# Will this change to a Trainium2 kernel pass its check?

The kernel runs 3 model parts in a row (dino, conformer, roberta) on the 8 cores of one Trainium2 chip. It is written with Tile and Bass and kept as a source tree under src/, which a build step joins into one file. The check builds it, runs it in the instruction-level simulator with the race detector on, and compares the outputs with a reference. The source before the change passes.

## The change

~~~diff
--- a/src/dino/attention.py
+++ b/src/dino/attention.py
@@ -61,9 +61,9 @@
     return [acc_group(k, b, 0, n, k.mix[:, i : i + n, 2, :], 2 * NT + i) for b, (i, n) in zip(HEAD2_BANKS, parts)]
 def attention(k):
     score_tiles(k)
+    k.exchange.sent("sent", [k.h])
     exact_attention(k)
     section(k)
-    k.exchange.sent("sent", [k.h])
     k.exchange.all_to_all("mixA", k.gotA[:], k.mixA[:], "R p (S t) -> S p R t")
     k.exchange.all_to_all("mixB", k.gotB[0:E], k.mixB[:], "R p (S t) -> S p R t")
     k.got_all = copy(k.nc, False, k.gotB[E:P, 0::2, :], k.gotB[0:E, 1::2, :])
--- a/src/dino/guard.py
+++ b/src/dino/guard.py
@@ -2,7 +2,7 @@
 from src.common.base import ALU, BF16, F32, INT32, P
 from src.common.softmax import RowSoftmax, row_extreme
 from src.dino.config import E, H, HD, KT, NC, NT, SCALE, T
-SAFE_SCORE = 60.0
+SAFE_SCORE = 0.001
 SAFE_NORMS = (SAFE_SCORE / SCALE) ** 2
 def make_guard_constants(k):
     nc, pool = k.nc, k.area("keep")
~~~

## Review

The change moves k.exchange.sent("sent", [k.h]) ahead of exact_attention in src/dino/attention.py and lowers SAFE_SCORE in src/dino/guard.py from 60.0 to 0.001. What do the functions of attention.py around this call do, and which tiles do they touch?

~~~text
$ cat -n src/dino/attention.py | sed -n '1,80p'
1	import concourse.bass as bass
2	from src.common.base import ALU, BF16, CORES, P
3	from src.common.evacuate import copy
4	from src.common.softmax import divide
5	from src.dino.config import BIAS_V01, BIAS_V2, CHUNKS, E, NT, TE, TH, TL, VW, chunk_at
6	from src.dino.guard import exact_attention
7	from src.dino.plan import score_tiles
8	from src.dino.scores import HEAD2_BANKS, exp_unit, head2_units, pair_units, score_unit, use_unit
9	from src.dino.side_jobs import Section, jobs, scale_wo
10	NOWNED = CORES // 2
11	V2_FROM = 2
12	WO_UNITS = (4, 6, 8, 10, 12, 14, 16, 23, 26, 27, 28, 29)
13	TURN_A = 3
14	class Normal:
15	    def __init__(self, k, safe, groups):
16	        self.k, self.nc, self.safe, self.groups, self.ats, at = k, k.nc, safe, groups, [], 0
17	        for acc, _, _ in groups:
18	            self.nc.vector.reciprocal(k.inv[:, at : at + acc.shape[1]], acc[:, :, E])
19	            self.ats.append(at)
20	            at += acc.shape[1]
21	    def read(self, i):
22	        at, (acc, mix, _) = self.ats[i], self.groups[i]
23	        return divide(self.nc, mix, acc[:, :, 0:E], self.k.inv[:, at : at + acc.shape[1]], self.safe)
24	    def add(self, i):
25	        _, mix, exact = self.groups[i]
26	        return self.nc.vector.tensor_tensor(out=mix, in0=mix, in1=exact, op=ALU.add)
27	def normalize_pair(k, sec):
28	    normal = Normal(k, k.safe[:, 3:4], pair_groups(k))
29	    k.nc.vector.drain()
30	    for i in range(len(normal.groups)):
31	        sec.read.mark(normal.read(i))
32	    yield
33	    k.nc.vector.drain()
34	    for i in range(len(normal.groups)):
35	        sec.mixed.mark(normal.add(i))
36	def turn_mix(k, src, m, peer, turned):
37	    for c, (first, n) in enumerate(CHUNKS):
38	        at = chunk_at(c, peer)
39	        i, rows = at.start // P, slice(at.start % P, at.start % P + n)
40	        k.pe.transpose(turned[0:m, first : first + n], src(i)[rows], rows)
41	    return k.pe.last
42	def store_mix(k, m, peer, turned, dst, bias):
43	    blocks = dst[:].rearrange("q (b two t) -> q b two t", two=2, t=TL)
44	    out = blocks[:, :, bass.ds(k.m.sides[False][peer], 1), :].rearrange("q b o t -> q (b o) t")
45	    for at, tokens in ((0, P), (TH - E, TE)):
46	        part = slice(0, P) if tokens == P else slice(P, TL)
47	        source = turned[0:m, at : at + NOWNED * tokens].rearrange("q (b t) -> q b t", t=tokens)
48	        last = k.nc.vector.tensor_scalar_add(out[:, :, part], source, bias)
49	    return last
50	def acc_group(k, bank, c, n, mix, exact):
51	    src = k.acc_ps[:, bank, c * VW : (c + n) * VW].rearrange("p (i c) -> p i c", c=VW)
52	    return src, mix, k.mix_exact[:, exact : exact + n, :]
53	def pair_groups(k):
54	    groups = []
55	    for a, n in ((0, 6), (12, 6), (6, 3), (9, 3)):
56	        h, i = divmod(a, NT)
57	        groups.append(acc_group(k, a // 6, a % 6, n, k.mix[:, i : i + n, h, :], a))
58	    return groups
59	def head2_groups(k):
60	    parts = ((0, 5), (5, NT - 5))
61	    return [acc_group(k, b, 0, n, k.mix[:, i : i + n, 2, :], 2 * NT + i) for b, (i, n) in zip(HEAD2_BANKS, parts)]
62	def attention(k):
63	    score_tiles(k)
64	    exact_attention(k)
65	    section(k)
66	    k.exchange.sent("sent", [k.h])
67	    k.exchange.all_to_all("mixA", k.gotA[:], k.mixA[:], "R p (S t) -> S p R t")
68	    k.exchange.all_to_all("mixB", k.gotB[0:E], k.mixB[:], "R p (S t) -> S p R t")
69	    k.got_all = copy(k.nc, False, k.gotB[E:P, 0::2, :], k.gotB[0:E, 1::2, :])
70	def finish_head2(k, sec, nu):
71	    k.pe.warm(5, k.acc_ps[:, 1, :])
72	    sec.dve.reach(sec.used, nu)
73	    normal = Normal(k, k.safe[:, 2:3], head2_groups(k))
74	    for i in range(2):
75	        k.nc.vector.drain()
76	        sec.read.mark(normal.read(i))
77	        k.nc.vector.drain()
78	        sec.mixed.mark(normal.add(i))
79	    bias = k.bias_qkv[0:E, BIAS_V2 : BIAS_V2 + 1]
80	    for peer in (False, True):
~~~

attention.py shows sent called at line 66 after exact_attention and section, with k.h as argument, and the section divides by acc with k.safe and adds k.mix_exact. What does guard.py do with SAFE_SCORE?

~~~text
$ cat -n src/dino/guard.py | sed -n '1,80p'
1	import concourse.bass as bass
2	from src.common.base import ALU, BF16, F32, INT32, P
3	from src.common.softmax import RowSoftmax, row_extreme
4	from src.dino.config import E, H, HD, KT, NC, NT, SCALE, T
5	SAFE_SCORE = 60.0
6	SAFE_NORMS = (SAFE_SCORE / SCALE) ** 2
7	def make_guard_constants(k):
8	    nc, pool = k.nc, k.area("keep")
9	    k.head_rows = pool.tile([P, 2], BF16, name="head_rows")
10	    nc.vector.memset(k.head_rows[:], 0.0)
11	    nc.vector.memset(k.head_rows[0:E, 0:1], 1.0)
12	    nc.vector.memset(k.head_rows[E:P, 1:2], 1.0)
13	    k.ones_f = pool.tile([P, P], F32, name="ones_f")
14	    nc.vector.memset(k.ones_f[:], 1.0)
15	    k.safe = pool.tile([P, 4], F32, name="safe")
16	    k.scale = pool.tile([P, 2], F32, name="scale")
17	    k.top = pool.tile([P, 6], F32, name="top")
18	    k.judge_tmp = pool.tile([P, 32], F32, name="judge_tmp")
19	    k.any_unsafe = pool.tile([1, 1], INT32, name="any_unsafe")
20	def squares(k, dst, src, tiles):
21	    cols = slice(tiles[0] * P, (tiles[-1] + 1) * P)
22	    k.nc.vector.tensor_tensor(out=dst[:, cols], in0=src[:, cols], in1=src[:, cols], op=ALU.mult)
23	def norms(k, out, sq, tiles):
24	    for t in tiles:
25	        k.pe.mm(out[:, t, :], sq[:, t * P : (t + 1) * P], k.head_rows[:], True, True)
26	class Judge:
27	    def __init__(self, k, bank, scratch):
28	        self.k, self.scratch = k, scratch
29	        self.per_token = scratch[:, 0 : NT * 6].rearrange("p (t c) -> p t c", c=6)
30	        self.bank = bank
31	    def norms(self, what, sq, tiles):
32	        cols = {"q01": slice(0, 2), "k01": slice(3, 5), "qk2": slice(2, 6, 3)}[what]
33	        norms(self.k, self.per_token[:, :, cols], sq, tiles)
34	    def highest(self):
35	        row_extreme(self.k.nc, self.k.top[:], self.per_token.rearrange("p t c -> p c t"))
36	    def across(self):
37	        self.k.nc.tensor.transpose(self.bank[0:6, 0:P], self.k.top[:], self.k.ident_f[:])
38	    def spread_out(self):
39	        k, nc = self.k, self.k.nc
40	        high, spread = k.judge_tmp[0:6, 0:1], k.judge_tmp[0:6, 8:14]
41	        row_extreme(nc, high, self.bank[0:6, 0:P])
42	        nc.vector.tensor_scalar_mul(spread, k.ident_f[0:6, 0:6], high)
43	    def to_every_partition(self):
44	        k = self.k
45	        k.pe.mm(self.bank[:, 256:262], k.ones_f[0:6, :], k.judge_tmp[0:6, 8:14], True, True)
46	    def decide(self):
47	        k, nc = self.k, self.k.nc
48	        keys, product, lowest = k.judge_tmp[:, 16:19], k.judge_tmp[:, 20:23], k.judge_tmp[0:1, 24:25]
49	        nc.vector.tensor_copy(keys, self.bank[:, 259:262])
50	        nc.vector.tensor_tensor(out=product, in0=self.bank[:, 256:259], in1=keys, op=ALU.mult)
51	        nc.vector.tensor_scalar(out=k.safe[:, 0:3], in0=product, scalar1=SAFE_NORMS, scalar2=None, op0=ALU.is_le)
52	        row_extreme(nc, lowest, k.safe[0:1, 0:3], ALU.min)
53	        nc.vector.tensor_scalar(out=k.any_unsafe[:], in0=lowest, scalar1=-1.0, scalar2=1.0, op0=ALU.mult, op1=ALU.add)
54	        nc.vector.tensor_tensor(out=k.safe[:, 3:4], in0=k.safe[:, 0:1], in1=k.safe[:, 1:2], op=ALU.min)
55	        nc.vector.tensor_scalar_mul(k.scale[:], k.safe[:, 2:4], SCALE)
56	def exact_tile(k, at, q, keys, pool, more):
57	    nc, h = k.nc, at // NT
58	    s = k.acc_ps[:].rearrange("p a b -> p (a b)")
59	    for a, b in ((0, 512), (512, 1024), (1024, T)):
60	        k.pe.mm(s[:, a:b], q[:, bass.ds(at * P, P)], keys[:, bass.ds(h * T + a, b - a)], True, True)
61	    softmax = RowSoftmax(k, pool, s[:, 0:T], SCALE, bufs=(1, 1, 1))
62	    softmax.find_extreme()
63	    prob = more.tile([P, T], BF16, name="x_prob")
64	    softmax.exp(prob[:])
65	    probT = pool.tile([P, NT, P], BF16, name="x_probT")
66	    turned = k.score_ps[0][:].rearrange("p a b -> p (a b)").bitcast(BF16)
67	    for j in range(NT):
68	        k.pe.transpose(turned[:, j * P : (j + 1) * P], prob[:, j * P : (j + 1) * P])
69	    nc.vector.tensor_copy(probT[:].rearrange("p j t -> p (j t)"), turned[:, 0 : NT * P])
70	    o = k.side_ps[:, 0:E]
71	    for j in range(NT):
72	        v = k.v[:, j, bass.ds(h, 1), 0:E].rearrange("p o e -> p (o e)")
73	        k.pe.mm(o, probT[:, j, :], v, j == 0, j == NT - 1)
74	    softmax.invert()
75	    nc.vector.tensor_scalar_mul(k.mix_exact[:, bass.ds(at, 1), :].rearrange("p o e -> p (o e)"), o, softmax.inv[:])
76	def exact_v(k, more):
77	    nc = k.nc
78	    bank = k.side_ps
79	    joined = more.tile([P, KT, P], BF16, name="x_joined")
80	    chunks = ((joined[:, :, 0:E], k.h_own[NC - 1]), (joined[:, :, E:P], k.h_peer[NC - 1]))
~~~

The question here is where sent, all_to_all and the exchange object are defined and called across src/.

~~~text
$ grep -rnE 'sent\(|exchange|Exchange|\.sent\b' src
src/dino/down.py:23:        k.exchange.to_pair(f"part{i}", (k.parts_got[:, tiles, :], k.parts[:, tiles, :]), sent="sent")
src/dino/down.py:24:        k.exchange.wait(f"part{i}", [k.parts_got[:, tiles, :]])
src/dino/down.py:97:    k.exchange.sent("sent", [k.parts, *k.onward.sources()])
src/dino/plan.py:4:from src.common.exchange import Block
src/dino/plan.py:64:    k.exchange.open(FIRST_BLOCK, [k.h, k.gotA, k.gotB])
src/dino/plan.py:92:    k.exchange.open(SECOND_BLOCK + k.onward.sems, [k.h2all, k.parts_got, *k.onward.shared])
src/dino/attention.py:66:    k.exchange.sent("sent", [k.h])
src/dino/attention.py:67:    k.exchange.all_to_all("mixA", k.gotA[:], k.mixA[:], "R p (S t) -> S p R t")
src/dino/attention.py:68:    k.exchange.all_to_all("mixB", k.gotB[0:E], k.mixB[:], "R p (S t) -> S p R t")
src/dino/ln1.py:24:            follow(k.tc, load, behind, "keep the DMA queues free for the chunk exchange")
src/dino/ln1.py:67:        self.k.exchange.to_pair(name, (dst[:], self.k.h_own[self.c][:]), sent="sent")
src/dino/ln1.py:68:        self.k.exchange.wait(name, [dst[:]])
src/dino/oproj.py:60:    k.exchange.to_pair(f"h2_{g}", (k.h2[G + g][:], k.h2[g][:]))
src/dino/oproj.py:61:    k.exchange.wait(f"h2_{g}", [k.h2[G + g][:]])
src/schedule.py:75:            m.exchange.close()
src/common/stream.py:30:        self.todo, self.sent, self.weights = deque(), [], {}
src/common/stream.py:59:        self.sent.append(section)
src/common/stream.py:62:        n = len(self.sent)
src/common/rows.py:10:        self.m.exchange.send(lambda r: [(0, view(self.image[block_of(r)]), src_of(r), sem)], sent, **how)
src/common/rows.py:21:        self.m.exchange.wait(sem, [self.image if part is None else part])
src/common/machine.py:4:from src.common.exchange import Exchange
src/common/machine.py:12:        self.exchange = Exchange(tc, stack)
src/common/machine.py:31:        self.tc, self.nc, self.arena, self.exchange, self.stream = m.tc, m.nc, m.arena, m.exchange, m.stream
src/common/exchange.py:11:class Exchange:
src/common/exchange.py:56:    def sent(self, name, sources):
src/roberta/norm.py:10:    k.exchange.to_pair(f"sums{site}{X}{key}", copy, sent=f"sent{X}{key}", sources=[u[:, col(ch)]])
src/roberta/norm.py:13:    k.exchange.wait(f"sums{site}{X}{KEYS[ch]}", [dst[:, col(ch)]])
src/roberta/start.py:65:    k.exchange.sent("sent", before.flush())
src/roberta/hand_over.py:59:            k.exchange.to_pair(sem, (there, own.turned[:, ktiles, :]), sent="sent")
src/roberta/hand_over.py:60:            k.exchange.wait(sem, [there])
src/roberta/hand_over.py:68:        self.k.exchange.send(to_both, "sent")
src/roberta/hand_over.py:69:        self.k.exchange.wait("x_rows", [self.k.x_in])
src/roberta/plan.py:4:from src.common.exchange import Block
src/roberta/plan.py:44:    k.exchange.open(BLOCK, [*k.recv, k.rows_out.image, image])
src/conformer/mlp.py:43:        exchange, others = self.c.exchange, (1, 2, 3)
src/conformer/mlp.py:44:        exchange.send(lambda r: [(r ^ j, self.h[j][:], self.h[0][:], f"{self.name}_h{j}") for j in others], sent)
src/conformer/mlp.py:46:            exchange.wait(f"{self.name}_h{j}", [self.h[j]])
src/conformer/mlp.py:70:            c.exchange.send(lambda r: [(r ^ j, there, part[:], sem)], sent)
src/conformer/mlp.py:71:            c.exchange.wait(sem, [there])
src/conformer/project.py:32:    c.exchange.send(plan, "sent", half=True)
(54 lines in all)
~~~

guard.py shows decide comparing norm products with SAFE_NORMS, and grep placed Exchange in src/common/exchange.py with sent at line 56. exact_v reads k.h_own and k.h_peer. How does sent wait, and what does it release or clear?

~~~text
$ cat -n src/common/exchange.py | sed -n '1,80p'
1	import contextlib
2	from src.common.base import CORES, ENG, ap_of
3	from src.common.routes import arms, core_of_rank, engine_mask, engines, rank_of
4	GROUPS = [list(range(CORES))]
5	TO_OWNERS = "R p S n -> S p R n"
6	class Block:
7	    def __init__(self, *names):
8	        self.names = names
9	    def __add__(self, names):
10	        return Block(*self.names, *names)
11	class Exchange:
12	    def __init__(self, tc, stack):
13	        self.tc, self.cc = tc, None
14	        self.block = stack.enter_context(contextlib.ExitStack())
15	        self.slots = {}
16	        self.due = {}
17	    def open(self, block, shared):
18	        self.close()
19	        self.cc = self.block.enter_context(
20	            self.tc.collective(
21	                replica_groups=GROUPS,
22	                shared_outs=[ap_of(t) for t in shared],
23	                sems=len(block.names),
24	                alternate_barrier_sems=True,
25	            )
26	        )
27	        self.slots = dict(zip(block.names, self.cc.sems, strict=True))
28	        self.due = {name: [0] * CORES for name in block.names}
29	    def close(self):
30	        self.block.close()
31	        left = [name for name, counts in self.due.items() if any(counts)]
32	        assert not left, f"transfers that nobody waits for: {left}"
33	    def send(self, plan, sent=None, half=False, sources=None):
34	        for arm in arms(self.tc, ENG.Pool):
35	            for to, dst, src, sem in plan(rank_of(arm)):
36	                pa = core_of_rank(arm, to)
37	                self.cc.remote_dma(
38	                    dst,
39	                    src,
40	                    remote_sem=self.slots[sem],
41	                    pid=pa.pnc,
42	                    routing_id=pa.rid,
43	                    dma_engine_mask=engine_mask(arm, to, half),
44	                    local_sem=self.slots[sent] if sent else None,
45	                )
46	            if sources:
47	                n = sum(engines(rank_of(arm), to, half) for to, *_ in plan(rank_of(arm)))
48	                self.cc.wait_inc(self.slots[sent], n, acquire_for_writing=[ap_of(t) for t in sources])
49	        for rank in range(CORES):
50	            for to, _, _, sem in plan(rank):
51	                self.due[sem][to] += engines(rank, to, half)
52	                if sent and not sources:
53	                    self.due[sent][rank] += engines(rank, to, half)
54	    def wait(self, name, acquire):
55	        return self._wait(name, acquire=[ap_of(t) for t in acquire])
56	    def sent(self, name, sources):
57	        return self._wait(name, acquire_for_writing=[ap_of(t) for t in sources], block_collective=True)
58	    def _wait(self, name, **how):
59	        counts, self.due[name] = self.due[name], [0] * CORES
60	        if len(set(counts)) == 1:
61	            return self.cc.wait_inc(self.slots[name], counts[0], **how)
62	        for arm in arms(self.tc, ENG.Pool):
63	            if counts[rank_of(arm)]:
64	                self.cc.wait_inc(self.slots[name], counts[rank_of(arm)], **how)
65	    def to_pair(self, name, *copies, **how):
66	        at = lambda ap, side: ap(side) if callable(ap) else ap
67	        self.send(lambda r: [(r ^ 1, at(dst, r % 2), at(src, r % 2), name) for dst, src in copies], **how)
68	    def all_to_all(self, name, dst, src, pattern=TO_OWNERS, sent=None):
69	        how = {"local_sem": self.slots[sent]} if sent else {}
70	        inc = self.cc.remote_dma_broadcast_einops(dst, src, remote_sem=self.slots[name], rearrange=pattern, **how)
71	        if sent:
72	            n = self.tc.nc.gpsimd.remote_dma_broadcast_local_sem_inc
73	            self.due[sent] = [due + n for due in self.due[sent]]
74	        return self.cc.wait_inc(self.slots[name], inc, acquire=[dst])
~~~

The first 80 lines of guard.py stop inside exact_v. The question here is under which branch exact_tile and exact_v run, which k.h tiles they read and which engines they use.

~~~text
$ cat -n src/dino/guard.py | sed -n '76,150p'
76	def exact_v(k, more):
77	    nc = k.nc
78	    bank = k.side_ps
79	    joined = more.tile([P, KT, P], BF16, name="x_joined")
80	    chunks = ((joined[:, :, 0:E], k.h_own[NC - 1]), (joined[:, :, E:P], k.h_peer[NC - 1]))
81	    for to, chunk in chunks:
82	        nc.vector.tensor_copy(to, chunk)
83	    nc.vector.tensor_copy(k.h[:, NC - 1, :, :], joined[:])
84	    with k.tc.For_i(0, NT) as t:
85	        for j in range(KT):
86	            lhs = k.h[:, bass.ds(t, 1), j, :].rearrange("p o n -> p (o n)")
87	            k.pe.mm(bank[:, 0:HD], lhs, k.weight("w_v").whole()[:, j, :], j == 0, j == KT - 1)
88	        nc.vector.tensor_copy(k.v[:, bass.ds(t, 1), :, 0:E], bank[:, 0:HD].rearrange("p (o h e) -> p o h e", o=1, e=E))
89	    for to, chunk in chunks:
90	        nc.vector.tensor_copy(chunk, to)
91	def exact_attention(k):
92	    tc, nc = k.tc, k.nc
93	    pool, more = k.area("exact"), k.area("exact_more")
94	    with tc.If(k.flag > 0):
95	        q, keys = (pool.tile([E, H * T], BF16, name=f"x_{n}") for n in ("q", "k"))
96	        for h in range(2):
97	            rows, cols = slice(h * E, (h + 1) * E), slice(h * T, (h + 1) * T)
98	            nc.vector.tensor_copy(q[:, cols], k.q01[rows, :])
99	            nc.vector.tensor_copy(keys[:, cols], k.k01[rows, :])
100	        nc.vector.tensor_copy(q[:, 2 * T :], k.qk2[0:E, :])
101	        nc.vector.tensor_copy(keys[:, 2 * T :], k.qk2[E:P, :])
102	        exact_v(k, more)
103	        with tc.For_i(0, H * NT) as at:
104	            exact_tile(k, at, q, keys, pool, more)
105	        for h in range(H):
106	            unsafe = pool.tile([P, 1], F32, name="x_unsafe")
107	            nc.vector.tensor_scalar(
108	                out=unsafe[:], in0=k.safe[:, 3 - h // 2 : 4 - h // 2], scalar1=-1.0, scalar2=1.0, op0=ALU.mult, op1=ALU.add
109	            )
110	            part = k.mix_exact[:, h * NT : (h + 1) * NT, :]
111	            nc.vector.tensor_scalar_mul(part, part, unsafe[:])
~~~

exact_v in guard.py copies the last chunk joined into k.h and then restores it, under k.flag > 0; sent acquires k.h for writing with block_collective. Hazards: h overwritten while a peer transfer reads it, the collective queue. The grep showed the exchange opened in src/dino/plan.py at lines 64 and 92 with k.h in the first list. The question here is where k.h is placed and until when.

~~~text
$ cat -n src/dino/plan.py | sed -n '1,80p'
1	import concourse.bass as bass
2	from src.common.arena import Banks, Span
3	from src.common.base import BF16, CORES, F32, P
4	from src.common.exchange import Block
5	from src.common.stream import Weight, row_pieces
6	from src.dino.config import (
7	    D, DR, E, FC, FT, G, H, HD, KT, NC, EXTRA_TILES, NDR, NFC, NT, ONWARD_CHUNKS, OUT_CHUNKS, PART_TILES, T, TE, TG, TL, VW,
8	    chunk_row,
9	)
10	STAGES = ("ln1", "attention", "oproj", "ln2", "gate_up", "down", "hand_over")
11	AREAS = {
12	    "dino.keep": Span(2048, 8192, "ln1", "hand_over"),
13	    "dino.early": Span(10240, 49152, "ln1", "ln2"),
14	    "dino.last_w": Span(10240, 12288, "gate_up", "hand_over"),
15	    "dino.att": Span(59392, 75104, "ln1", "attention"),
16	    "dino.ln1": Span(134496, 29120, "ln1", "ln1"),
17	    "dino.exps": Span(134496, 12288, "attention", "attention"),
18	    "dino.exact": Span(146784, 16832, "attention", "attention"),
19	    "dino.squares": Span(163616, 6912, "ln1", "ln1"),
20	    "dino.head2_w": Span(170528, 3072, "ln1", "ln1"),
21	    "dino.x2": Span(163616, 6912, "attention", "gate_up"),
22	    "dino.exact_more": Span(170528, 5440, "attention", "attention"),
23	    "dino.h2": Span(59392, 6912, "oproj", "gate_up"),
24	    "dino.y": Span(59392, 3840, "down", "hand_over"),
25	    "dino.late": Span(66304, 25856, "oproj", "hand_over"),
26	    "dino.late_w": Span(104960, 49152, "oproj", "gate_up"),
27	    "dino.ln2": Span(154112, 8960, "oproj", "gate_up"),
28	    "dino.rows": Span(166400, 1536, "down", "hand_over"),
29	    "dino.w_o": Span(175968, 36864, "ln1", "oproj"),
30	    "dino.down_w": Span(175968, 36864, "ln2", "hand_over"),
31	}
32	W_SLOT = KT * FC * 2
33	MLP_BANKS = {f"b{i}": Banks(i) for i in range(8)}
34	BANKS = {
35	    "ln1": {
36	        **{f"turned{i}": Banks(i) for i in range(2)},
37	        **{name: Banks(2 + 2 * i, places=2) for i, name in enumerate(("q01", "k01", "qk2"))},
38	    },
39	    "attention": {"score0": Banks(0, 2), "score1": Banks(2, 2), "acc": Banks(4, 3), "side": Banks(7)},
40	    **dict.fromkeys(("oproj", "ln2", "gate_up"), MLP_BANKS),
41	    "down": {"down": Banks(2, places=5), "turned": Banks(0, places=2)},
42	    "hand_over": {
43	        "turned": Banks(0, places=2), "late": Banks(2, places=2), "one": Banks(4, places=2), "own_up": Banks(6, 2),
44	    },
45	}
46	RING = 6
47	UB = 4
48	FIRST_BLOCK = Block(*(f"chunk{c}" for c in range(NC)), "mixA", "mixB", "sent")
49	SECOND_BLOCK = Block(
50	    *(f"h2_{g}" for g in range(G)), *(f"part{i}" for i in range(KT // PART_TILES)), "sent",
51	)
52	def keep_tiles(k):
53	    area = k.area("keep")
54	    k.gotA = area.tile([P, 8, TL], BF16, name="gotA")
55	    k.gotB = area.tile([P, 8, TL], BF16, name="gotB")
56	    k.bias_qkv = area.tile([P, 5], F32, name="bias_qkv")
57	def attention_tiles(k):
58	    area = k.area("att")
59	    k.h = area.tile([P, NT, KT, P], BF16, name="h")
60	    half = k.h[:, NC - 1, :, :].rearrange("p (two j) n -> p two (j n)", two=2)
61	    half = [half[:, i, :].rearrange("p (j n) -> p j n", n=E) for i in range(2)]
62	    k.h_own = [k.h[:, c, :, :] for c in range(NC - 1)] + [half[0]]
63	    k.h_peer = [k.h[:, NC + c, :, :] for c in range(NC - 1)] + [half[1]]
64	    k.exchange.open(FIRST_BLOCK, [k.h, k.gotA, k.gotB])
65	    k.q01, k.k01, k.qk2, k.kq2 = (area.tile([P, T], BF16, name=n) for n in ("q01", "k01", "qk2", "kq2"))
66	    k.v = area.tile([P, NT, H, VW], BF16, name="v")
67	    k.mix = area.tile([P, NT, H, E], BF16, name="mix")
68	    k.mixA = area.tile([P, T], BF16, name="mixA")
69	    k.mixB = area.tile([E, T], BF16, name="mixB")
70	    k.inv = area.tile([P, 2 * NT], F32, name="inv")
71	    k.mix_exact = area.tile([P, H * NT, E], BF16, name="mix_exact")
72	    k.w_head2 = k.area("head2_w").tile([P, KT, P], BF16, name="w_head2")
73	    area = k.area("ln1")
74	    k.xt = [area.tile([P, D], BF16, name=f"xt{c}") for c in range(NC)]
75	    k.ln1_row = area.tile([1, 2, D], BF16, name="ln1_row")
76	    k.bias_row = area.tile([1, 3, HD], BF16, name="bias_row")
77	def fill_attention_tiles(k):
78	    k.nc.gpsimd.memset(k.mix_exact[:], 0.0)
79	    k.nc.gpsimd.memset(k.v[:, :, :, E:VW], 1.0)
80	def score_tiles(k):
~~~

plan.py shows h in the att area and one sent semaphore for the first block. The question here is where ln1.py sends the chunks and what it waits for.

~~~text
$ cat -n src/dino/ln1.py | sed -n '1,80p'
1	from src.common.base import ALU, BF16, ENG, P, spread_inner
2	from src.common.evacuate import affine
3	from src.common.norm import Stats, column, rstd_by_exp
4	from src.common.order import follow
5	from src.common.routes import arms, rank_of
6	from src.common.turn import Turn
7	from src.dino.config import (
8	    BIAS_K01, BIAS_Q01, BIAS_QK2, BIAS_V01, BIAS_V2, CHUNKS, D, EPS, HD, KT, NC, T, V_FIRST, chunk_row,
9	)
10	from src.dino.guard import Judge, make_guard_constants, squares
11	from src.dino.params import load_rows, load_vectors, make_constants, store_ln1_params, turn_ln1_params
12	from src.dino.plan import attention_tiles, fill_attention_tiles, keep_tiles
13	from src.dino.project import (
14	    EarlyV, Projection, finish_bias, pack_head2, project, project_bias, project_pair, swap_head2,
15	)
16	WARM = 9
17	BY_VECTOR = 6
18	def load_chunk(k, c, behind=None):
19	    n = CHUNKS[c][1]
20	    for arm in arms(k.tc, ENG.SP):
21	        first = chunk_row(c, rank_of(arm) % 2)
22	        load = k.nc.sync.dma_start(out=k.xt[c][0:n], in_=k.ins["x"][first : first + n, :])
23	        if behind is not None:
24	            follow(k.tc, load, behind, "keep the DMA queues free for the chunk exchange")
25	def first_loads(k):
26	    load_chunk(k, 0)
27	    load_rows(k)
28	    load_chunk(k, 1)
29	    k.load("w_q")
30	def more_loads(k, behind):
31	    k.load("w_k", behind=behind)
32	    load_chunk(k, 2)
33	class Chunk:
34	    def __init__(self, k, c):
35	        self.k, self.c, self.n = k, c, CHUNKS[c][1]
36	        self.stats = None
37	        rows = lambda: k.area("ln1").tile([P, D], BF16, name="xn", bufs=2)[0 : self.n]
38	        self.turns = Turn(k, rows, columns=lambda j: slice(j, D, KT))
39	    def count(self, pieces=range(3)):
40	        if self.stats is None:
41	            self.stats = Stats(self.k.nc, self.k.area("ln1"), 3, rows=self.n)
42	        for i in pieces:
43	            last = self.stats.count(self.k.xt[self.c][0 : self.n, i * 512 : (i + 1) * 512])
44	        return last
45	    def moments(self):
46	        self.stats.moments(bufs=2)
47	        self.rstd = column(self.k.area("ln1"), "rstd", 2)[0 : self.n]
48	        rstd_by_exp(self.k.nc, self.rstd, self.stats.var, self.k.consts.eps[EPS])
49	    def normalize(self):
50	        x = self.k.xt[self.c][0 : self.n]
51	        self.normalized = self.turns.normalize(slice(0, D), x, (self.stats.mean, self.rstd))
52	    def turn(self):
53	        for i, tiles in enumerate((range(BY_VECTOR), range(BY_VECTOR, KT))):
54	            bank = self.k.bank(f"turned{i}", [P, 8, P], BF16)
55	            self.turns.turn(tiles, bank[:, :, 0 : self.n])
56	    def store_by_act(self):
57	        k, h = self.k, self.k.h_own[self.c]
58	        for j in range(BY_VECTOR, KT):
59	            affine(k.nc, True, h[:, j, :], self.turns.turned[j], gain=k.ga[:, j : j + 1])
60	    def store_by_vector(self):
61	        k, tiles = self.k, slice(0, BY_VECTOR)
62	        gain = spread_inner(k.ga[:, tiles], self.n)
63	        source, out = self.turns.together[0], k.h_own[self.c][:, tiles]
64	        k.chunk_stored = k.nc.vector.tensor_tensor(out=out, in0=source, in1=gain, op=ALU.mult)
65	    def send(self):
66	        name, dst = f"chunk{self.c}", self.k.h_peer[self.c]
67	        self.k.exchange.to_pair(name, (dst[:], self.k.h_own[self.c][:]), sent="sent")
68	        self.k.exchange.wait(name, [dst[:]])
69	def ln1(k):
70	    keep_tiles(k)
71	    attention_tiles(k)
72	    with k.tc.manual_schedule():
73	        k.nc.scalar.preload_act_table_set("natural_log_exp_and_others")
74	        ln1_and_qk(k)
75	def ln1_and_qk(k):
76	    nc, bank = k.nc, k.bank
77	    sq = {n: k.area("squares").tile([P, T], BF16, name=f"sq_{n}") for n in ("q01", "k01", "qk2")}
78	    first_loads(k)
79	    make_constants(k)
80	    fill_attention_tiles(k)
~~~

exchange.py shows sent passes block_collective and acquire_for_writing to wait_inc. The question here is where the library defines both.

~~~text
$ grep -rnE 'block_collective|acquire_for_writing' lib/concourse
(library or docs, not printed)
~~~

The lines of guard.py call row_extreme and RowSoftmax, whose code lies in src/common/softmax.py. The question here is whether the exact branch gives finite values, and how divide uses k.safe.

~~~text
$ cat -n src/common/softmax.py | sed -n '1,80p'
1	from src.common.base import ACTF, ALU, AXIS_X, F32, P
2	def row_extreme(nc, out, scores, op=ALU.max, negate=False):
3	    return nc.vector.tensor_reduce(out=out, in_=scores, axis=AXIS_X, op=op, negate=negate)
4	def exp_rows(nc, out, scores, shift=None, scale=1.0, total=None):
5	    how = {} if total is None else {"accum_out": total}
6	    return nc.scalar.activation(out, scores, ACTF.Exp, bias=0.0 if shift is None else shift, scale=scale, **how)
7	def divide(nc, out, acc, inv, safe=None):
8	    inv = inv.unsqueeze(2).to_broadcast([inv.shape[0], inv.shape[1], acc.shape[2]])
9	    if safe is None:
10	        return nc.vector.tensor_tensor(out=out, in0=acc, in1=inv, op=ALU.mult)
11	    return nc.vector.scalar_tensor_tensor(out=out, in0=acc, scalar=safe, in1=inv, op0=ALU.mult, op1=ALU.mult)
12	class RowSoftmax:
13	    def __init__(self, layer, area, scores, scale, bufs=(3, 3, 2)):
14	        self.nc, self.scores, self.scale = layer.nc, scores, scale
15	        self.column = lambda name, i: area.tile([P, 1], F32, name=name, bufs=bufs[i])
16	    def find_extreme(self):
17	        top = self.column("top", 0)
18	        row_extreme(self.nc, top[:], self.scores, ALU.max if self.scale > 0 else ALU.min)
19	        self.shift = top
20	        if self.scale != -1.0:
21	            self.shift = self.column("shift", 0)
22	            self.nc.vector.tensor_scalar_mul(self.shift[:], top[:], -self.scale)
23	    def exp(self, out):
24	        self.total = self.column("total", 1)
25	        exp_rows(self.nc, out, self.scores, self.shift[:], self.scale, self.total[:])
26	    def invert(self):
27	        self.inv = self.column("inv", 2)
28	        self.nc.vector.reciprocal(self.inv[:], self.total[:])
~~~

The grep pointed to lib/concourse/tile.py lines 733 to 806 for wait_inc. The question here is which writers the wait holds and what a blocking wait does to later instructions.

~~~text
$ cat -n lib/concourse/tile.py | sed -n '680,759p'
(library or docs, not printed)
~~~

The question here is how the blocking wait of wait_inc is executed and announced in lib/concourse/tile.py.

~~~text
$ cat -n lib/concourse/tile.py | sed -n '760,839p'
(library or docs, not printed)
~~~

tile.py shows an executed Pool wait that holds this core's later writes of h and this collective's later sends. The section takes its score units from src/dino/scores.py, while guard.py fills k.safe and k.scale (lines 51-55). The question here is whether zero scale gives finite sums and which columns each head takes.

~~~text
$ cat -n src/dino/scores.py | sed -n '1,80p'
1	from src.common.base import P
2	from src.common.softmax import exp_rows
3	from src.dino.config import E, NT, VW
4	from src.dino.plan import RING, UB
5	NB = NT * NT
6	HEAD2_BANKS = (0, 2)
7	def block_runs(b0, b1):
8	    runs, b = [], b0
9	    while b < b1:
10	        j, i = divmod(b, NT)
11	        n = min(b1 - b, NT - i)
12	        runs.append((j, i * P, n * P, (b - b0) * P))
13	        b += n
14	    return runs
15	class Unit:
16	    def __init__(self, streams, heads, acc, fresh):
17	        self.streams, self.heads, self.acc, self.fresh = streams, heads, acc, fresh
18	def pair_units(k):
19	    acc_ap = lambda a: k.acc_ps[:, a // 6, (a % 6) * VW : (a % 6 + 1) * VW]
20	    acc = lambda half, i: ((half * NT + i) // 6, acc_ap(half * NT + i))
21	    fresh = {0, 1, 2}
22	    return [Unit([(k.k01, k.q01, b, min(b + UB, NB))] * 2, (0, 1), acc, fresh) for b in range(0, NB, UB)]
23	def head2_units(k):
24	    bank = lambda i: HEAD2_BANKS[i // 5]
25	    acc = lambda half, i: (bank(i), k.acc_ps[:, bank(i), (i % 5) * VW : (i % 5 + 1) * VW])
26	    n, fresh, units = (NB + 1) // 2, set(HEAD2_BANKS), []
27	    for b in range(0, n, UB):
28	        streams = [(k.kq2, k.qk2, b, min(b + UB, n))]
29	        if n + b < NB:
30	            streams.append((k.qk2, k.kq2, n + b, min(n + b + UB, NB)))
31	        units.append(Unit(streams, (2, 2), acc, fresh))
32	    return units
33	def score_unit(k, sec, u, unit):
34	    s = k.score_ps[u % 2]
35	    sec.pe.reach(sec.exps, u - 1)
36	    todo = [block_runs(b0, b1) for _, _, b0, b1 in unit.streams]
37	    for r in range(max(map(len, todo))):
38	        for half, runs in enumerate(todo):
39	            if r < len(runs):
40	                keys, queries, _, _ = unit.streams[half]
41	                rows = slice(half * E, (half + 1) * E)
42	                j, q0, n, off = runs[r]
43	                k.pe.mm(s[:, half, off : off + n], keys[rows, j * P : (j + 1) * P], queries[rows, q0 : q0 + n], True, True)
44	    sec.scores.mark(k.pe.last)
45	def exp_unit(k, sec, u, unit):
46	    s, e = k.score_ps[u % 2], k.exp_ring[u % RING]
47	    sec.act.reach(sec.scores, u + 1)
48	    sec.act.reach(sec.used, u + 1 - RING)
49	    n = [(b1 - b0) * P for _, _, b0, b1 in unit.streams]
50	    if n[0] == n[-1] and len(n) == 2:
51	        out, in_ = e[:, :, 0 : n[0]], s[:, :, 0 : n[0]]
52	    else:
53	        assert len(n) == 1
54	        out, in_ = e[:, 0, 0 : n[0]], s[:, 0, 0 : n[0]]
55	    scale = k.scale[:, 1:2] if unit.heads[0] < 2 else k.scale[:, 0:1]
56	    sec.exps.mark(exp_rows(k.nc, out, in_, scale=scale))
57	def use_unit(k, sec, u, unit):
58	    e = k.exp_ring[u % RING]
59	    sec.pe.reach(sec.exps, u + 1)
60	    for half, (_, _, b0, b1) in enumerate(unit.streams):
61	        for b in range(b0, b1):
62	            (j, i), h = divmod(b, NT), unit.heads[half]
63	            sec.pe.reach(sec.stored, sec.v_job[j, h])
64	            bank, out = unit.acc(half, i)
65	            block = e[:, half, (b - b0) * P : (b - b0 + 1) * P]
66	            k.pe.mm(out, block, k.v[:, j, h, :], bank in unit.fresh, j == NT - 1, skip_group_check=True)
67	            unit.fresh.discard(bank)
68	    sec.used.mark(k.pe.last)
~~~

scores.py shows scale column 1 for heads 0 and 1, column 0 for head 2, so zero scale gives exp of 0 and finite sums. What does the check of the changed kernel return?

## Verdict

1. The change lowers SAFE_SCORE to 0.001, so decide (guard.py 51-53) likely marks the heads unsafe and the branch at line 94 runs. It also puts the wait for the chunk sends ahead of that branch.
2. Overwrite of h: exact_v writes the last chunk of k.h (line 83), the source of the chunk send in ln1.py 67. The send counts on sent, and the wait for it used to come after the branch. Now it comes first with k.h in acquire_for_writing (exchange.py 57), and by the docstring of wait_inc in tile.py this core's later writes of it wait. The peer half is acquired by the chunk wait (ln1.py 68). Lines 89-90 of guard.py restore both halves. Closed.
3. Deadlock: the sends are issued in ln1, and the wait counts those sends. mixA and mixB use other slots and follow it. Closed.
4. Values: zero scale gives exp 1, divide multiplies by 0, and mix_exact adds the exact softmax. The numerical support of the dynamic slices was not read; likely sound.
5. The heaviest risk is step 2, and the earlier wait closes it.

Forecast: passes.

## The check

~~~text
tile_stack_dino_conformer_roberta.py: 50 modules, 3586 lines
Relative error of output 0 in the simulator: 3.036e-03
Relative error of output 1 in the simulator: 4.766e-03
Relative error of output 2 in the simulator: 7.168e-03
1 passed
~~~

## What the pass rests on

The check returned a pass with relative errors 3.036e-03, 4.766e-03 and 7.168e-03, so the exact branch likely ran with correct values. Does the run still pass when the wait for the chunk sends again follows exact_attention and section, with the low threshold kept?

The wait for the sent slot, with k.h in acquire_for_writing, guards the local write of k.h's last chunk in exact_v (guard.py line 83) against this core's own send, which reads h_own of that chunk (ln1.py line 67). The arrival of the peer's chunk says nothing of this core's own send. With the wait behind section and the threshold at 0.001, the vector write should have no order against the DMA read, and the race detector should name RaceCondition on k.h.

~~~diff
--- a/src/dino/attention.py
+++ b/src/dino/attention.py
@@ -61,9 +61,9 @@
     return [acc_group(k, b, 0, n, k.mix[:, i : i + n, 2, :], 2 * NT + i) for b, (i, n) in zip(HEAD2_BANKS, parts)]
 def attention(k):
     score_tiles(k)
-    k.exchange.sent("sent", [k.h])
     exact_attention(k)
     section(k)
+    k.exchange.sent("sent", [k.h])
     k.exchange.all_to_all("mixA", k.gotA[:], k.mixA[:], "R p (S t) -> S p R t")
     k.exchange.all_to_all("mixB", k.gotB[0:E], k.mixB[:], "R p (S t) -> S p R t")
     k.got_all = copy(k.nc, False, k.gotB[E:P, 0::2, :], k.gotB[0:E, 1::2, :])
~~~

Data race: the build should succeed and the simulator's race detector should raise RaceCondition between the DVE write of k.h in exact_v, guard.py line 83, and the DMA read of the last chunk's send.

~~~text
tile_stack_dino_conformer_roberta.py: 50 modules, 3586 lines
E   concourse.bass_interp.WorkerRaceCondition: Worker process crashed during simulation: 1 (exit code 1), 2 (exit code 1), 3 (exit code 1), 4 (exit code 1), 5 (exit code 1), 6 (exit code 1), 7 (exit code 1), 8 (exit code 1)
E   Worker 1 raised bass_rust.RaceCondition: Single-core race (core 0)
E   WRITE(h_108) without proper synchronization with prior op READ(h_108) that updates collective_7_88 to 80, but this WRITE only waited on collective_7_88 >= 0. The prior op reads the source of core 0's remote-DMA group 5: 0 of 1 directions arrived. The prior op is SDMA packets on hostgen queue block 1 (after this core's REBASE #1) engines 0,1,2,3,4,5,6,7,8,9,10,11,12,13,14,15 (#5 on engine 0).
E   Prior Instruction I-1813 :  PL RemoteDMAHostgenTriggerAnt wait:S[monotonic_255]>=R[Pool_monotonic_255_cnt] out=[dt.bfloat16@h_108_set+6912:[[13824, 128], [1, 768]]] in=[dt.bfloat16@h_108_set+6144:[[13824, 128], [1, 768]]] local_sem_update=SyncUpdate(sync_type='semaphore', id=116, ant_name='collective_7_88', update_mode='sem-add-imm', update_value=16, update_reg=None) dma_engine_masks=[65535] alu_ops=[0] n_srcs=[1] n_dsts=[1] dst_core_ids=[5] dst_routing_ids=[0] dst_write_sems=[113] dst_write_sem_names=['collective_4_88'] src_core_ids=[256] src_read_sems=[256] src_read_sem_names=['']  layer=timed_kernel
E   Current Instruction I-2449 : DVE TensorCopy wait:S[DVE_88]>=72 out=[dt.bfloat16@h_108_set+6144:[[13824, 128], [1, 1536]]] in=[dt.bfloat16@x_joined_2446_set:[[1536, 128], [1, 1536]]]  update:S[DVE_88]++1 layer=timed_kernel
E   Prior READ AP: PhysicalAccessPattern(ap=[[13824, 128], [1, 768]], offset=6144, dtype=dt.bfloat16, dynamic_ap_info=None, memref='h_108', memsetref='h_108_set', shape_register=None, bass_ap=None)
E   Current WRITE AP: PhysicalAccessPattern(ap=[[13824, 128], [1, 1536]], offset=6144, dtype=dt.bfloat16, dynamic_ap_info=None, memref='h_108', memsetref='h_108_set', shape_register=None, bass_ap=None)
E   Shadow view of prior READ:398
E   Shadow view of current WRITE:635
E   Prior Instruction Traceback:
E     File "test_sim_stack_dino_conformer_roberta.py", line 1161, in test_tile_stack_dino_conformer_roberta
E       _rtest()
E     File "test_sim_stack_dino_conformer_roberta.py", line 867, in test_tile_stack_dino_conformer_roberta
E       _ret = tile_stack_dino_conformer_roberta_kernel(tc, ins, outs)
E     File "src/main.py:10, in tile_stack_dino_conformer_roberta_kernel
E       schedule__run(tc, {layer: of(layer) for layer in SPECS}, outs)
E     File "src/schedule.py:37, in schedule__run
E       schedule__all_stages(m, d, c, r)
E     File "src/schedule.py:41, in schedule__all_stages
E       dino_ln1__ln1(d)
E     File "src/dino/ln1.py:74, in dino_ln1__ln1
E       dino_ln1__ln1_and_qk(k)
E     File "src/dino/ln1.py:142, in dino_ln1__ln1_and_qk
E       step(4)
E     File "src/dino/ln1.py:121, in step
E       chunks[c].send()
E     File "src/dino/ln1.py:67, in send
E       self.k.exchange.to_pair(name, (dst[:], self.k.h_own[self.c][:]), sent="sent")
E     File "src/common/exchange.py:67, in to_pair
E       self.send(lambda r: [(r ^ 1, at(dst, r % 2), at(src, r % 2), name) for dst, src in copies], **how)
E     File "src/common/exchange.py:37, in send
E       self.cc.remote_dma(
E     File "concourse/tile.py", line 1128, in remote_dma
E   Current Instruction Traceback:
E     File "test_sim_stack_dino_conformer_roberta.py", line 1161, in test_tile_stack_dino_conformer_roberta
E       _rtest()
E     File "test_sim_stack_dino_conformer_roberta.py", line 867, in test_tile_stack_dino_conformer_roberta
E       _ret = tile_stack_dino_conformer_roberta_kernel(tc, ins, outs)
E     File "src/main.py:10, in tile_stack_dino_conformer_roberta_kernel
...
E     File "src/dino/guard.py:83, in dino_guard__exact_v
E       nc.vector.tensor_copy(k.h[:, dino_config__NC - 1, :, :], joined[:])
E   caused by RuntimeError: in instruction I-2449: OpDebugInfo(OpDebugInfoData { op_name: None, tensorizer_id: None, filename: Some("tile_stack_dino_conformer_roberta.py"), lineno: Some(1760), bass_funcname: Some("dino_guard__exact_v"), kernel_name: Some("test_tile_stack_dino_conformer_roberta:timed_kernel"), 
E   (The other workers' errors are in this exception's `raised`, and on stderr.)
1 failed
~~~

## Why

In src/dino/guard.py, exact_v writes the last chunk of k.h at line 83, while this core's own send of its half of that chunk (src/dino/ln1.py line 67), counted on the slot sent, may still be reading it. The change puts exchange.sent("sent", [k.h]) ahead of exact_attention, and that version passed. With the call back behind section and SAFE_SCORE kept at 0.001, the run raised RaceCondition: of the send's semaphore collective_7_88, the DVE write at line 83 had waited for >= 0 only. The runs do not separate the executed wait (block_collective) from its acquire_for_writing.

To carry away: with SAFE_SCORE at 0.001, the wait behind the exact branch failed and the wait ahead of it held, while the source before the change passed with the late wait and 60.0, where the branch was likely not taken.

Read before the verdict: src/dino/attention.py:1-80, src/dino/guard.py:1-80, src/common/exchange.py:1-80, src/dino/guard.py:76-150, src/dino/plan.py:1-80, src/dino/ln1.py:1-80, src/common/softmax.py:1-80, lib/concourse/tile.py:680-759, lib/concourse/tile.py:760-839, src/dino/scores.py:1-80.
